# Will this change to a Trainium2 kernel pass its check?

The kernel runs 3 model parts in a row (ast, sdxl, stablelm) on the 8 cores of one Trainium2 chip. It is written with Tile and Bass and kept as a source tree under src/, which a build step joins into one file. The check builds it, runs it in the instruction-level simulator with the race detector on, and compares the outputs with a reference. The source before the change passes.

## The change

~~~diff
--- a/src/ast/config.py
+++ b/src/ast/config.py
@@ -1,9 +1,10 @@
-from src.common.shapes import CORES, PART
+from src.common.quad import AXES, FOUR
+from src.common.shapes import PART
 LAYERS = 2
 WIDTH = 768
 COLS = WIDTH // PART
 WHOLE = 1
-HIDDEN = 3072 // CORES // PART
+HIDDEN = 3072 // FOUR // PART
 WARM, WARM_UP, WARM_OUT, WARM_NORM, WARM_SUM = (12, 0), 13, 6, 8, 8
 GATHER_WAVES = 3
 EPS = "eps5"
@@ -16,8 +17,8 @@
     "ast_b_k": (None, PAIR),
     "ast_w_v": (None, None, PAIR),
     "ast_b_v": (None, PAIR),
-    "ast_w_up": (None, None, ALL),
-    "ast_b_up": (None, ALL),
-    "ast_w_down": (None, ALL, None),
+    "ast_w_up": (None, None, AXES),
+    "ast_b_up": (None, AXES),
+    "ast_w_down": (None, AXES, None),
 }
 
--- a/src/ast/mlp.py
+++ b/src/ast/mlp.py
@@ -3,19 +3,19 @@
 from src.common import mlp
 from src.common.banks import Banks
 from src.common.follow import Follow
-from src.common.gathered import Gathered
+from src.common.quad import Quad
 from src.common.products import Job
 from src.common.section import Section
 from src.common.shapes import PART
 from src.common.shares import Shares
 def follow(env, i, cols):
-    columns = Gathered(env, f"a{i}.2", cfg.COLS, cfg.GATHER_WAVES)
+    columns = Quad(env, f"a{i}.2", cfg.COLS, cfg.GATHER_WAVES)
     at = i * cfg.COLS
     return Follow(env, env.tile("a.x")[:], env.tile(f"a{i}.n2")[:], "work1", cfg.EPS, columns.mine, columns.size, lambda k: cols.col("g_m", at + k), lambda k: cols.col("b_m", at + k))
 def gather(env, i):
-    Gathered(env, f"a{i}.2", cfg.COLS, cfg.GATHER_WAVES).send()
+    Quad(env, f"a{i}.2", cfg.COLS, cfg.GATHER_WAVES).send()
 def forward(env, i, cols):
-    source, shares = Gathered(env, f"a{i}.2", cfg.COLS, cfg.GATHER_WAVES), Shares(env, f"a{i}", WAVES)
+    source, shares = Quad(env, f"a{i}.2", cfg.COLS, cfg.GATHER_WAVES), Shares(env, f"a{i}", WAVES)
     weight = env.tile(f"a{i}.wup")
     with Section(env, f"a{i}_mlp") as s:
         banks = Banks(env)
@@ -23,8 +23,7 @@
         hidden = mlp.Hidden(s, banks, env.tile(f"a{i}.hid"))
         jobs = []
         for m in range(cfg.HIDDEN):
-            bank = mlp.PAIRS[m]
-            jobs.append(Job(weight, slice(m * PART, (m + 1) * PART), bank, hidden.gelu(m, bank, cols.col("b_up", i * cfg.HIDDEN + m))))
+            jobs.append(Job(weight, slice(m * PART, (m + 1) * PART), m, hidden.gelu(m, m, cols.col("b_up", i * cfg.HIDDEN + m))))
         mlp.up(s, banks, source, cfg.COLS, jobs)
         mlp.down(s, banks, hidden, env.tile(f"a{i}.wdown"), cfg.HIDDEN, shares, cfg.HIDDEN)
 def send(env, i):
--- a/src/ast/plan.py
+++ b/src/ast/plan.py
@@ -1,5 +1,5 @@
 from src.ast import config as cfg
-from src.common import columns, gathered, shares
+from src.common import columns, gathered, quad, shares
 from src.common.arena import Buffer
 from src.common.heads import HALF
 from src.common.shapes import BF16, CORES, F32, HEAD, PART, SHARD
@@ -23,8 +23,8 @@
         Buffer(f"{a}.mf", [HEAD, CORES, 2, HALF], BF16, f"{a}.qkv", f"{a}.out"),
         Buffer(f"{a}.ms", [HEAD, CORES, HALF], BF16, f"{a}.qkv", f"{a}.out"),
         Buffer(f"{a}.n2", [SHARD, cfg.WIDTH], BF16, f"{a}.out", f"{a}.mnorm"),
-        *gathered.buffers(f"{a}.2", cfg.COLS, cfg.GATHER_WAVES, SHARD, f"{a}.out", f"{a}.up", f"{a}.qkv"),
-        Buffer(f"{a}.hid", [PART, cfg.HIDDEN, CORES * SHARD], BF16, f"{a}.up", f"{a}.up"),
+        *quad.buffers(f"{a}.2", cfg.COLS, cfg.GATHER_WAVES, f"{a}.out", f"{a}.up", f"{a}.qkv"),
+        Buffer(f"{a}.hid", [PART, cfg.HIDDEN, quad.TOKENS], BF16, f"{a}.up", f"{a}.up"),
         *shares.buffers(a, WAVES, f"{a}.mnorm", f"{a}.sum"),
     ]
 def buffers():
--- a/src/common/exchange.py
+++ b/src/common/exchange.py
@@ -2,6 +2,7 @@
 from concourse.libnrt import CoreAddress, get_dma_mask_from_physical, logical_to_physical_core_id
 from src.common.shapes import CORES
 EVERYONE = [list(range(CORES))]
+PEERS = {1: 0x000F, 2: 0x03F0, 3: 0xFC00}
 class Exchange:
     def __init__(self, env):
         self.env, self.last, self.sent = env, None, 0
@@ -19,6 +20,20 @@
         self.send([[pair] for pair in pairs], "repeat", "R p f -> S p R f")
     def swap(self, waves, settle=False):
         self.send(waves, "rearrange", "R p S f -> S p R f", settle)
+    def among_four(self, waves):
+        tc, targets = self.env.tc, [dst[:, 1:, :] for dst, _ in waves]
+        self.sent += 1
+        with tc.collective(replica_groups=EVERYONE, shared_outs=targets, sems=len(waves), stream=("four", self.sent)) as group:
+            for arm in tc.SwitchCoreId([mybir.EngineType.Pool]):
+                here = arm.logical - arm.logical % CORES
+                for arrived, (dst, source) in zip(group.sems, waves):
+                    for k, engines in PEERS.items():
+                        there = logical_to_physical_core_id(here + (arm.logical % CORES ^ k), arm.node_id_4)
+                        assert engines & get_dma_mask_from_physical(arm.pa.phys, there) == engines
+                        core = CoreAddress.from_physical(there)
+                        group.remote_dma(dst[:, k, :], source(k), remote_sem=arrived, pid=core.pnc, routing_id=core.rid, dma_engine_mask=engines)
+            for arrived, target in zip(group.sems, targets):
+                self.last = group.wait_inc(arrived, sum(engines.bit_count() for engines in PEERS.values()), acquire=[target])
     def on_first(self, work):
         for arm in self.env.tc.SwitchCoreId([mybir.EngineType.SP]):
             if arm.logical % CORES == 0:
--- a/src/common/mlp.py
+++ b/src/common/mlp.py
@@ -1,43 +1,42 @@
 from src.common import products
-from src.common.products import Job, pair, wide
+from src.common.products import Job
+from src.common.quad import FOUR, TOKENS
 from src.common.shapes import ACT, ALU, PART, SHARD
-PAIRS = (0, 2, 4, 6)
+BANKS = 8
 class Hidden:
     def __init__(self, s, banks, tile):
         self.s, self.env, self.banks, self.tile, self.ready = s, s.env, banks, tile, {}
     def block(self, m):
-        return wide(self.tile[:, m, :])
+        return self.tile[:, m, :]
     def gelu(self, m, bank, bias):
         def done(made):
-            token = self.s.do("act", self.env.nc.scalar.activation, self.block(m), pair(self.banks, bank, slice(0, PART)), ACT.Gelu_apprx_tanh, bias=bias, needs=(made,))
+            token = self.s.do("act", self.env.nc.scalar.activation, self.block(m), self.banks.flat(bank)[:, :TOKENS], ACT.Gelu_apprx_tanh, bias=bias, needs=(made,))
             self.ready[m] = (token,)
-            self.banks.release(bank, 2, token)
+            self.banks.release(bank, 1, token)
         return done
     def gate(self, m, bank, bias):
         def done(made):
             here, nc = self.block(m), self.env.nc
             needs = (made, *self.ready[m])
-            token = self.s.do("dve", nc.vector.scalar_tensor_tensor, out=here, in0=pair(self.banks, bank, slice(0, PART)), scalar=bias, in1=here, op0=ALU.add, op1=ALU.mult, needs=needs)
+            token = self.s.do("dve", nc.vector.scalar_tensor_tensor, out=here, in0=self.banks.flat(bank)[:, :TOKENS], scalar=bias, in1=here, op0=ALU.add, op1=ALU.mult, needs=needs)
             self.ready[m] = (token,)
-            self.banks.release(bank, 2, token)
+            self.banks.release(bank, 1, token)
         return done
 def up(s, banks, source, depth, jobs):
-    for first in range(0, len(jobs), len(PAIRS)):
+    for first in range(0, len(jobs), BANKS):
         rounds = [range(depth)] if first else source.rounds()
-        products.run(s, banks, source.group, jobs[first : first + len(PAIRS)], rounds, begun=None if first else s.env.stream.signal)
+        products.run(s, banks, source.tokens, jobs[first : first + BANKS], rounds, begun=None if first else s.env.stream.signal, pieces=1)
 def down(s, banks, hidden, weight, depth, shares, turn):
     env = s.env
     env.nc.scalar.preload_act_table_set(SOFTMAX_TABLE)
-    def moving(k, i):
-        return hidden.tile[:, k, i * products.PIECE : (i + 1) * products.PIECE]
     for c in range(sum(shares.waves)):
-        bank = PAIRS[(turn + c) % len(PAIRS)]
-        dst = shares.part(c).rearrange("p (i s) t -> p i s t", i=2)
-        def done(made, bank=bank, dst=dst, c=c):
-            src = pair(banks, bank, slice(0, PART)).rearrange("p i (s t) -> p i s t", t=SHARD)
+        bank = (turn + c) % BANKS
+        def done(made, bank=bank, c=c):
+            src = banks.flat(bank)[:, :TOKENS].rearrange("p (s t) -> p s t", t=SHARD)
             engine, copy = (("dve", env.nc.vector.tensor_copy), ("act", env.nc.scalar.copy))[c % 2]
-            token = s.do(engine, copy, dst, src, needs=(made,))
-            banks.release(bank, 2, token)
-        products.run(s, banks, moving, [Job(weight, slice(c * PART, (c + 1) * PART), bank, done)], [range(depth)], lambda k: hidden.ready[k])
+            banks.release(bank, 1, s.do(engine, copy, shares.part(c), src, needs=(made,)))
+        job = Job(weight, slice(c * PART, (c + 1) * PART), bank, done)
+        products.run(s, banks, lambda k, _: hidden.block(k), [job], [range(depth)], lambda k: hidden.ready[k], pieces=1)
 SOFTMAX_TABLE = "natural_log_exp_and_others"
+assert TOKENS == FOUR * SHARD
 
--- a/src/common/products.py
+++ b/src/common/products.py
@@ -6,16 +6,16 @@
     def __init__(self, weight, cols, bank, done):
         self.weight, self.cols, self.bank, self.done = weight, cols, bank, done
         self.rows = cols.stop - cols.start
-def run(s, banks, moving, jobs, rounds, ready=lambda k: (), beside=iter(()), begun=None):
+def run(s, banks, moving, jobs, rounds, ready=lambda k: (), beside=iter(()), begun=None, pieces=2):
     for part in rounds:
         last = part is rounds[-1]
         for job in jobs:
-            for i in (0, 1):
+            for i in range(pieces):
                 out = banks.flat(job.bank + i)[: job.rows, :PIECE]
                 for k in part:
                     begin, end = part is rounds[0] and k == part[0], last and k == part[-1]
                     needs = (*ready(k), *(banks.needs(job.bank + i) if begin else ()))
-                    made = s.matmul(out, job.weight[:, k, job.cols], moving(k, i), begin, end, needs, end and i == 1)
+                    made = s.matmul(out, job.weight[:, k, job.cols], moving(k, i), begin, end, needs, end and i == pieces - 1)
                     if begun and last:
                         begun = begun()
                 for other in itertools.islice(beside, 1):
--- /dev/null
+++ b/src/common/quad.py
@@ -0,0 +1,33 @@
+from src.common.arena import Buffer
+from src.common.shapes import BF16, PART, SHARD
+FOUR = 4
+TOKENS = FOUR * SHARD
+AXES = ("core_b", "hbm")
+def buffers(tag, cols, waves, first, last, free):
+    size = cols // waves
+    return [
+        b
+        for i in range(waves)
+        for b in (
+            Buffer(f"{tag}.qs{i}", [PART, size, SHARD], BF16, first, last),
+            Buffer(f"{tag}.q{i}", [PART, FOUR, size, SHARD], BF16, free, last),
+        )
+    ]
+class Quad:
+    def __init__(self, env, tag, cols, waves):
+        self.env, self.size, self.waves = env, cols // waves, waves
+        assert self.size * waves == cols
+        self.sent = [env.tile(f"{tag}.qs{i}") for i in range(waves)]
+        self.all = [env.tile(f"{tag}.q{i}") for i in range(waves)]
+    def mine(self, k):
+        return self.sent[k // self.size][:, k % self.size, :]
+    def send(self):
+        pairs = [(dst[:].rearrange("p s k t -> p s (k t)"), src[:].rearrange("p k t -> p (k t)")) for dst, src in zip(self.all, self.sent)]
+        self.env.exchange.among_four([(dst, lambda k, src=src: src) for dst, src in pairs])
+        for dst, src in pairs:
+            self.env.nc.vector.tensor_copy(dst[:, 0, :], src)
+    def rounds(self):
+        return [range(at, at + self.size) for at in range(0, self.size * self.waves, self.size)]
+    def tokens(self, k, _):
+        return self.all[k // self.size][:, :, k % self.size, :]
+
--- a/src/common/shares.py
+++ b/src/common/shares.py
@@ -1,15 +1,16 @@
 from src.common.arena import Buffer
 from src.common.banks import Banks
+from src.common.quad import FOUR
 from src.common.section import Section
-from src.common.shapes import ALU, BF16, CORES, PART, SHARD
+from src.common.shapes import ALU, BF16, PART, SHARD
 PER_BANK = 4
 def buffers(tag, waves, first, last):
     return [
         b
         for i, n in enumerate(waves)
         for b in (
-            Buffer(f"{tag}.part{i}", [PART, CORES, n, SHARD], BF16, first, last),
-            Buffer(f"{tag}.shares{i}", [PART, CORES * n * SHARD], BF16, first, last),
+            Buffer(f"{tag}.part{i}", [PART, FOUR * n * SHARD], BF16, first, last),
+            Buffer(f"{tag}.shares{i}", [PART, FOUR * n * SHARD], BF16, first, last),
         )
     ]
 class Shares:
@@ -20,33 +21,29 @@
     def part(self, c):
         for tile, n in zip(self.parts, self.waves):
             if c < n:
-                return tile[:, :, c, :]
+                return tile[:].rearrange("p (s c t) -> p s c t", c=n, t=SHARD)[:, :, c, :]
             c -= n
-    def wave(self, c):
-        return next(i for i in range(len(self.waves)) if c < sum(self.waves[: i + 1]))
     def send(self):
-        flat, waves = "p s c t -> p s (c t)", []
-        for dst, src in zip(self.shares, self.parts):
-            waves.append([(dst[:].rearrange("p (s f) -> p s f", s=CORES), src[:].rearrange(flat))])
-        self.env.exchange.swap(waves)
+        by_slot = "p (s f) -> p s f"
+        pairs = [(dst[:].rearrange(by_slot, s=FOUR), src[:].rearrange(by_slot, s=FOUR)) for dst, src in zip(self.shares, self.parts)]
+        self.env.exchange.among_four([(dst, lambda k, src=src: src[:, k, :]) for dst, src in pairs])
     def add(self, x, bias, follow, warm):
         env = self.env
         with Section(env, f"{self.tag}_sum") as s:
             banks, at, bank = Banks(env), 0, 0
             follow.begin(s, banks)
             s.warm(banks.flat(0), warm[0])
-            for tile, n in zip(self.shares, self.waves):
+            for part, tile, n in zip(self.parts, self.shares, self.waves):
                 for first in range(0, n, PER_BANK):
                     count = min(PER_BANK, n - first)
                     width = count * PART
                     out, here = banks.flat(bank)[:, :width], x[:, at : at + width]
                     s.matmul(out, env.tile("ones")[:1, :], bias[:, at : at + width], stop=False)
                     for j in range(count):
-                        starts = [(r * n + first + j) * SHARD for r in (CORES - 1, *range(CORES - 1))]
-                        pairs = [(tile[:, start : min(start + PART, tile.shape[1])], env.tile("ident")[:]) for start in starts]
-                        for i, (lhs, rhs) in enumerate(pairs):
-                            last = i == CORES - 1 and j == count - 1
-                            made = s.matmul(out[: lhs.shape[1], j * PART : (j + 1) * PART], lhs, rhs, False, last, mark=last)
+                        for r in (*range(FOUR - 1, 0, -1), 0):
+                            start, src = (r * n + first + j) * SHARD, tile if r else part
+                            lhs, last = src[:, start : min(start + PART, src.shape[1])], r == 0 and j == count - 1
+                            made = s.matmul(out[: lhs.shape[1], j * PART : (j + 1) * PART], lhs, env.tile("ident")[:], False, last, mark=last)
                     token = s.do("dve", env.nc.vector.tensor_tensor, out=here, in0=here, in1=out[:SHARD], op=ALU.add, needs=(made,))
                     follow.added(at, width, token)
                     at, bank = at + width, bank + 1
--- a/src/sdxl/config.py
+++ b/src/sdxl/config.py
@@ -1,4 +1,5 @@
-from src.common.shapes import CORES, HEAD, PART
+from src.common.quad import AXES, FOUR
+from src.common.shapes import HEAD, PART
 WIDTH = 1280
 NEXT_WIDTH = 2048
 COLS = WIDTH // PART
@@ -6,7 +7,7 @@
 MEM_COLS = 2048 // PART
 WHOLE = 2
 MINE = (WHOLE + 1) * HEAD
-HIDDEN = 5120 // CORES // PART
+HIDDEN = 5120 // FOUR // PART
 WARM, WARM_UP, WARM_OUT, WARM_NORM, WARM_SUM = 3, 11, 6, 8, 8
 GATHER_WAVES = 5
 EPS = "eps5"
@@ -14,10 +15,10 @@
 SHARDING = {
     **{f"sdxl_w_{n}": (None, PAIR) for n in ("q", "k", "v")},
     **{f"sdxl_w_{n}": (None, ALL) for n in ("ck", "cv")},
-    "sdxl_w_gate": (None, ALL),
-    "sdxl_b_gate": (ALL,),
-    "sdxl_w_up": (None, ALL),
-    "sdxl_b_up": (ALL,),
-    "sdxl_w_down": (ALL, None),
+    "sdxl_w_gate": (None, AXES),
+    "sdxl_b_gate": (AXES,),
+    "sdxl_w_up": (None, AXES),
+    "sdxl_b_up": (AXES,),
+    "sdxl_w_down": (AXES, None),
 }
 
--- a/src/sdxl/layer.py
+++ b/src/sdxl/layer.py
@@ -5,7 +5,8 @@
         ("s.wckv", lambda: weights.cross_memory(env)),
         ("s.wqkv", lambda: weights.qkv(env)),
         ("s.wof", lambda: weights.out(env)),
-        *((f"s.w{n}", lambda n=n: weights.plain(env, n)) for n in ("cq", "co", "gate", "up", "down")),
+        *((f"s.w{n}", lambda n=n: weights.plain(env, n)) for n in ("cq", "co", "down")),
+        *((f"s.w{n}{h}", lambda n=n, h=h: weights.half(env, n, h)) for h in (0, 1) for n in ("gate", "up")),
     ]
 def first_norm(env, cols):
     return attention.follow(env, cols, (env.tile("a.x")[:], env.tile("y0")[:]))
--- a/src/sdxl/mlp.py
+++ b/src/sdxl/mlp.py
@@ -1,7 +1,7 @@
 from src.common import mlp
 from src.common.banks import Banks
 from src.common.follow import Follow
-from src.common.gathered import Gathered
+from src.common.quad import Quad
 from src.common.products import Job
 from src.common.section import Section
 from src.common.shapes import PART
@@ -9,22 +9,21 @@
 from src.sdxl import config as cfg
 from src.sdxl.plan import WAVES
 def follow(env, cols):
-    columns = Gathered(env, "s.2", cfg.COLS, cfg.GATHER_WAVES)
+    columns = Quad(env, "s.2", cfg.COLS, cfg.GATHER_WAVES)
     return Follow(env, env.tile("s.x")[:], env.tile("s.n2")[:], "work0", cfg.EPS, columns.mine, columns.size, lambda k: cols.col("g_m", k), lambda k: cols.col("b_m", k))
 def gather(env):
-    Gathered(env, "s.2", cfg.COLS, cfg.GATHER_WAVES).send()
+    Quad(env, "s.2", cfg.COLS, cfg.GATHER_WAVES).send()
 def forward(env, cols):
-    source, shares = Gathered(env, "s.2", cfg.COLS, cfg.GATHER_WAVES), Shares(env, "s", WAVES)
-    gate, lin = env.tile("s.wgate"), env.tile("s.wup")
+    source, shares = Quad(env, "s.2", cfg.COLS, cfg.GATHER_WAVES), Shares(env, "s", WAVES)
+    per = cfg.HIDDEN // 2
     with Section(env, "s_mlp") as s:
         banks = Banks(env)
         s.warm(banks.flat(0), cfg.WARM_UP)
-        hidden = mlp.Hidden(s, banks, env.tile("s.hid"))
-        jobs = []
+        hidden, jobs = mlp.Hidden(s, banks, env.tile("s.hid")), []
         for m in range(cfg.HIDDEN):
-            at, columns = mlp.PAIRS[2 * m % 4], slice(m * PART, (m + 1) * PART)
-            jobs.append(Job(gate, columns, at, hidden.gelu(m, at, cols.col("b_gate", m))))
-            jobs.append(Job(lin, columns, at + 2, hidden.gate(m, at + 2, cols.col("b_up", m))))
+            bank, columns = 2 * m % mlp.BANKS, slice(m % per * PART, (m % per + 1) * PART)
+            jobs.append(Job(env.tile(f"s.wgate{m // per}"), columns, bank, hidden.gelu(m, bank, cols.col("b_gate", m))))
+            jobs.append(Job(env.tile(f"s.wup{m // per}"), columns, bank + 1, hidden.gate(m, bank + 1, cols.col("b_up", m))))
         mlp.up(s, banks, source, cfg.COLS, jobs)
         mlp.down(s, banks, hidden, env.tile("s.wdown"), cfg.HIDDEN, shares, 2 * cfg.HIDDEN)
 def send(env):
--- a/src/sdxl/plan.py
+++ b/src/sdxl/plan.py
@@ -1,4 +1,4 @@
-from src.common import columns, gathered, shares
+from src.common import columns, gathered, quad, shares
 from src.common.arena import Buffer
 from src.common.heads import HALF
 from src.common.shapes import BF16, CORES, F32, HEAD, PART, SHARD
@@ -41,17 +41,17 @@
         Buffer("s.wqkv", [PART, cfg.COLS, 3 * cfg.MINE], BF16, "a1.up", "s.qkv"),
         Buffer("s.wof", [PART, CORES, cfg.WIDTH], BF16, "s.qkv", "s.out"),
         Buffer("s.wos", [HEAD, CORES // 2, cfg.WIDTH], BF16, "s.qkv", "s.out"),
-        Buffer("s.wgate", [PART, cfg.COLS, cfg.HIDDEN * PART], BF16, "s.out", "s.up"),
-        Buffer("s.wup", [PART, cfg.COLS, cfg.HIDDEN * PART], BF16, "s.out", "s.up"),
-        Buffer("s.wdown", [PART, cfg.HIDDEN, cfg.WIDTH], BF16, "s.out", "s.up"),
+        *(Buffer(f"s.wgate{h}", [PART, cfg.COLS, cfg.HIDDEN // 2 * PART], BF16, stage, "s.up") for h, stage in enumerate(("s.out", "s.cross"))),
+        *(Buffer(f"s.wup{h}", [PART, cfg.COLS, cfg.HIDDEN // 2 * PART], BF16, stage, "s.up") for h, stage in enumerate(("s.out", "s.cross"))),
+        Buffer("s.wdown", [PART, cfg.HIDDEN, cfg.WIDTH], BF16, "s.up", "s.up"),
         Buffer("s.n1", [SHARD, cfg.WIDTH], BF16, "a1.sum", "s.norm"),
         *gathered.buffers("s.1", cfg.COLS, cfg.GATHER_WAVES, SHARD, "a1.sum", "s.qkv", "a1.mnorm"),
         *(Buffer(f"s.mu{u}", [HEAD, CORES, HALF], BF16, "s.qkv", "s.out") for u in range(2 * cfg.WHOLE + 1)),
         Buffer("s.mf", [PART, CORES, 2, HALF], BF16, "s.attn", "s.out"),
         Buffer("s.ms", [HEAD, CORES, HALF], BF16, "s.attn", "s.out"),
         Buffer("s.n2", [SHARD, cfg.WIDTH], BF16, "s.cout", "s.mnorm"),
-        *gathered.buffers("s.2", cfg.COLS, cfg.GATHER_WAVES, SHARD, "s.cout", "s.up", "s.cross"),
-        Buffer("s.hid", [PART, cfg.HIDDEN, CORES * SHARD], BF16, "s.up", "s.up"),
+        *quad.buffers("s.2", cfg.COLS, cfg.GATHER_WAVES, "s.cout", "s.up", "s.cross"),
+        Buffer("s.hid", [PART, cfg.HIDDEN, quad.TOKENS], BF16, "s.up", "s.up"),
         *shares.buffers("s", WAVES, "s.mnorm", "s.sum"),
         Buffer("y1", [SHARD, cfg.NEXT_WIDTH], BF16, "s.sum", "s.publish"),
         Buffer("y1.all", [SHARD, CORES - 1, cfg.WIDTH], BF16, "s.sum", "l.attn"),
--- a/src/sdxl/weights.py
+++ b/src/sdxl/weights.py
@@ -25,6 +25,9 @@
     return [(by_pair[0], view[:size]), (by_pair[1], view[size + HEAD :]), (env.tile("s.wos")[:], view[size : size + HEAD])]
 def plain(env, name):
     return [(env.tile(f"s.w{name}")[:], env.ins[f"sdxl_w_{name}"].rearrange(BY_BLOCK, p=PART))]
+def half(env, name, h):
+    width = cfg.HIDDEN // 2 * PART
+    return [(env.tile(f"s.w{name}{h}")[:], env.ins[f"sdxl_w_{name}"].rearrange(BY_BLOCK, p=PART)[:, :, h * width : (h + 1) * width])]
 class Vectors(Columns):
     def __init__(self, env):
         super().__init__(env, "s", COLUMNS)
~~~

## Review

The change replaces the MLP's eight-core gathers and swaps by exchanges among four cores with remote_dma and splits the SDXL gate and up weights into halves. First the axes: beside core_b and hbm, which mesh names do PAIR and ALL stand for in the source?

~~~text
$ grep -rnE 'core_[a-z]\b|"hbm"|PAIR\b|ALL\b|Mesh|SHARDING' src
src/main.py:24:    return {**ast_config.SHARDING, **sdxl_config.SHARDING, **stablelm_config.SHARDING}
src/sdxl/config.py:13:PAIR, ALL = ("core_a", "core_b"), ("core_a", "core_b", "hbm")
src/sdxl/config.py:14:SHARDING = {
src/sdxl/config.py:15:    **{f"sdxl_w_{n}": (None, PAIR) for n in ("q", "k", "v")},
src/sdxl/config.py:16:    **{f"sdxl_w_{n}": (None, ALL) for n in ("ck", "cv")},
src/sdxl/config.py:17:    "sdxl_w_gate": (None, ALL),
src/sdxl/config.py:18:    "sdxl_b_gate": (ALL,),
src/sdxl/config.py:19:    "sdxl_w_up": (None, ALL),
src/sdxl/config.py:20:    "sdxl_b_up": (ALL,),
src/sdxl/config.py:21:    "sdxl_w_down": (ALL, None),
src/ast/config.py:10:PAIR, ALL = ("core_a", "core_b"), ("core_a", "core_b", "hbm")
src/ast/config.py:11:SHARDING = {
src/ast/config.py:12:    "ast_x": (ALL, None),
src/ast/config.py:13:    "ast_w_q": (None, None, PAIR),
src/ast/config.py:14:    "ast_b_q": (None, PAIR),
src/ast/config.py:15:    "ast_w_k": (None, None, PAIR),
src/ast/config.py:16:    "ast_b_k": (None, PAIR),
src/ast/config.py:17:    "ast_w_v": (None, None, PAIR),
src/ast/config.py:18:    "ast_b_v": (None, PAIR),
src/ast/config.py:19:    "ast_w_up": (None, None, ALL),
src/ast/config.py:20:    "ast_b_up": (None, ALL),
src/ast/config.py:21:    "ast_w_down": (None, ALL, None),
src/stablelm/config.py:12:ALL = ("core_a", "core_b", "hbm")
src/stablelm/config.py:13:SHARDING = {
src/stablelm/config.py:14:    **{f"stablelm_w_{n}": (None, ALL) for n in ("q", "k", "v", "o")},
src/stablelm/config.py:15:    **{f"stablelm_b_{n}": (ALL,) for n in ("q", "k", "v")},
~~~

The grep showed ALL as core_a, core_b, hbm and PAIR as core_a, core_b, so AXES shards over the last two axes, a set of four ranks with one core_a. Next src/main.py: where do the buffers, stages and weight loads go?

~~~text
$ cat -n src/main.py | sed -n '1,80p'
1	from contextlib import ExitStack
2	from src import schedule
3	from src.ast import config as ast_config
4	from src.ast import layer as ast_layer
5	from src.ast import plan as ast_plan
6	from src.common import consts, heads, mlp, units
7	from src.common.arena import Arena, Buffer
8	from src.common.env import Env
9	from src.common.exchange import Exchange
10	from src.common.norm import WORK
11	from src.common.shapes import F32, PART
12	from src.common.stream import Stream
13	from src.schedule import FIRST, LAST, STAGES
14	from src.sdxl import config as sdxl_config
15	from src.sdxl import layer as sdxl_layer
16	from src.sdxl import plan as sdxl_plan
17	from src.sdxl import weights as sdxl_weights
18	from src.stablelm import config as stablelm_config
19	from src.stablelm import layer as stablelm_layer
20	from src.stablelm import plan as stablelm_plan
21	from src.stablelm import weights as stablelm_weights
22	SBUF_BYTES = 212_800
23	def input_shard_spec():
24	    return {**ast_config.SHARDING, **sdxl_config.SHARDING, **stablelm_config.SHARDING}
25	def all_buffers():
26	    return [
27	        *consts.buffers(FIRST, LAST),
28	        *heads.buffers(FIRST, LAST),
29	        *units.buffers(FIRST, LAST),
30	        *(Buffer(f"work{i}", [PART, WORK], F32, FIRST, LAST) for i in (0, 1)),
31	        *ast_plan.buffers(),
32	        *sdxl_plan.buffers(),
33	        *stablelm_plan.buffers(),
34	    ]
35	def tile_stack_ast_sdxl_stablelm_kernel(tc, ins, outs):
36	    with ExitStack() as stack:
37	        env = Env(tc, ins, outs)
38	        env.arena = Arena(tc, stack, all_buffers(), STAGES, SBUF_BYTES)
39	        env.exchange, env.stream = Exchange(env), Stream(env)
40	        tc.nc.scalar.preload_act_table_set(mlp.SOFTMAX_TABLE)
41	        s_cols, l_cols = sdxl_weights.Vectors(env), stablelm_weights.Vectors(env)
42	        work = {
43	            **ast_layer.stages(env, lambda: sdxl_layer.first_norm(env, s_cols)),
44	            **sdxl_layer.stages(env, s_cols, lambda: stablelm_layer.first_norm(env, l_cols)),
45	            **stablelm_layer.stages(env, l_cols),
46	        }
47	        schedule.run(env, work, [*ast_layer.loads(env), *sdxl_layer.loads(env), *stablelm_layer.loads(env)])
~~~

The lines of src/main.py showed that all buffers go to one Arena with SBUF_BYTES 212,800 and that schedule.run is given the stages as a dict and the loads as one list. Next src/schedule.py: which stage starts each load, in which order?

~~~text
$ cat -n src/schedule.py | sed -n '1,80p'
1	STAGES = (
2	    ["setup", "a0.norm", "a.vectors", "a0.qkv", "a0.attn", "s.vectors", "l.vectors", "a0.out", "a0.mnorm", "a0.up", "a0.down", "s.columns", "a0.sum"]
3	    + ["a1.norm", "s.memory", "a1.qkv", "a1.attn", "a1.out", "a1.mnorm", "a1.up", "a1.down", "a1.sum"]
4	    + ["s.norm", "s.heads", "l.tables", "s.qkv", "s.attn", "s.out", "a.publish", "s.cross", "s.cout", "s.mnorm", "s.up", "s.down", "s.sum"]
5	    + ["l.norm", "s.publish", "l.qkv", "l.attn", "l.out", "l.end"]
6	)
7	FIRST, LAST = STAGES[0], STAGES[-1]
8	def run(env, work, loads):
9	    assert set(work) == set(STAGES), set(work) ^ set(STAGES)
10	    for stage in STAGES:
11	        before = env.stream.signals
12	        with env.nc.named_scope(stage):
13	            work[stage]()
14	            for name, make in loads:
15	                if env.arena.buffers[name].first == stage:
16	                    env.stream.load(name.replace(".", "_"), make(), env.stream.signals if env.stream.signals > before else 0)
~~~

schedule.py runs a stage's work before its loads. Next src/common/stream.py: on which queue, behind which signals and with which waits do weight loads run, and what does signal() count?

~~~text
$ cat -n src/common/stream.py | sed -n '1,60p'
1	RING = 8
2	class Stream:
3	    def __init__(self, env):
4	        self.env, self.turn, self.signals = env, 0, 0
5	        self.ring = [env.tc.alloc_semaphore(f"stream{i}") for i in range(RING)]
6	        self.go = env.tc.alloc_semaphore("stream_go")
7	    def signal(self):
8	        self.env.nc.tensor.sem_inc(self.go, 1)
9	        self.signals += 1
10	    def load(self, name, loads, behind):
11	        queue, arrived = self.env.nc.sync, self.ring[self.turn % RING]
12	        self.turn += 1
13	        tiles = {view.tensor.name: self.env.arena.by_tensor[view.tensor.name] for view, _ in loads}
14	        with self.env.tc.tile_critical(name="load_" + name, done={(arrived, 16 * len(loads)): [t[:] for t in tiles.values()]}):
15	            if behind:
16	                queue.wait_ge(self.go, behind)
17	            for view, source in loads:
18	                queue.dma_start(out=view, in_=source).then_inc(arrived, 16)
~~~

Those lines showed stream.load as a section on nc.sync, behind the go count when behind is nonzero. Next src/sdxl/plan.py: which buffers live through s.out, s.cross and s.up, and which columns and waves does it set?

~~~text
$ cat -n src/sdxl/plan.py | sed -n '1,70p'
1	from src.common import columns, gathered, shares
2	from src.common.arena import Buffer
3	from src.common.heads import HALF
4	from src.common.shapes import BF16, CORES, F32, HEAD, PART, SHARD
5	from src.sdxl import config as cfg
6	COLUMNS = 6 * cfg.COLS + 2 * cfg.HIDDEN
7	WAVES = (4, 3, 2, 1)
8	def memory():
9	    each = cfg.WIDTH // CORES
10	    return [
11	        Buffer("s.wckv", [PART, cfg.MEM_COLS, 2 * each], BF16, "a0.up", "s.memory"),
12	        Buffer("s.memr", [PART, cfg.MEM_COLS * PART], BF16, "a0.up", "s.memory"),
13	        Buffer("s.mem", [PART, cfg.MEM_COLS, PART], BF16, "s.memory", "s.memory"),
14	        Buffer("s.kv", [PART, 2 * each], BF16, "s.memory", "a1.qkv"),
15	        Buffer("s.keys", [PART, CORES, each], BF16, "a0.up", "s.heads"),
16	        Buffer("s.values", [PART, CORES, each], BF16, "a0.up", "s.heads"),
17	        Buffer("s.ck", [HEAD + 1, 2, cfg.COLS, cfg.MEM], BF16, "s.heads", "s.cross"),
18	        Buffer("s.cv", [PART, 2 * cfg.COLS, HEAD + 1], BF16, "s.heads", "s.cross"),
19	    ]
20	def cross():
21	    pairs = cfg.WIDTH // PART
22	    return [
23	        Buffer("s.wcq", [PART, cfg.COLS, cfg.WIDTH], BF16, "s.qkv", "s.cross"),
24	        Buffer("s.wco", [PART, cfg.COLS, cfg.WIDTH], BF16, "s.out", "s.cout"),
25	        Buffer("s.cn", [SHARD, cfg.WIDTH], BF16, "s.out", "s.cross"),
26	        Buffer("s.ch", [PART, cfg.COLS, SHARD], BF16, "s.out", "s.cross"),
27	        Buffer("s.cq", [HEAD + 1, 2, pairs, SHARD], BF16, "s.cross", "s.cross"),
28	        Buffer("s.cneg", [SHARD, 2 * pairs], BF16, "s.cross", "s.cross"),
29	        Buffer("s.cp", [PART, 2, pairs, SHARD], BF16, "s.cross", "s.cross"),
30	        Buffer("s.crinv", [SHARD, 2 * pairs], F32, "s.cross", "s.cross"),
31	        Buffer("s.cmix", [SHARD, 2 * pairs, HEAD], BF16, "s.cross", "s.cross"),
32	        *(Buffer(f"s.cm{h}", [PART, cfg.COLS // 2, SHARD], BF16, "s.cross", "s.cout") for h in (0, 1)),
33	    ]
34	def buffers():
35	    return [
36	        *columns.buffers("s", COLUMNS, "s.vectors", "s.columns", "s.sum"),
37	        *(Buffer(f"s.{n}", [1, cfg.WIDTH], BF16, "s.vectors", "s.sum") for n in ("bo", "bco", "bdown")),
38	        *memory(),
39	        *cross(),
40	        Buffer("s.x", [SHARD, cfg.WIDTH], F32, "s.norm", "s.sum"),
41	        Buffer("s.wqkv", [PART, cfg.COLS, 3 * cfg.MINE], BF16, "a1.up", "s.qkv"),
42	        Buffer("s.wof", [PART, CORES, cfg.WIDTH], BF16, "s.qkv", "s.out"),
43	        Buffer("s.wos", [HEAD, CORES // 2, cfg.WIDTH], BF16, "s.qkv", "s.out"),
44	        Buffer("s.wgate", [PART, cfg.COLS, cfg.HIDDEN * PART], BF16, "s.out", "s.up"),
45	        Buffer("s.wup", [PART, cfg.COLS, cfg.HIDDEN * PART], BF16, "s.out", "s.up"),
46	        Buffer("s.wdown", [PART, cfg.HIDDEN, cfg.WIDTH], BF16, "s.out", "s.up"),
47	        Buffer("s.n1", [SHARD, cfg.WIDTH], BF16, "a1.sum", "s.norm"),
48	        *gathered.buffers("s.1", cfg.COLS, cfg.GATHER_WAVES, SHARD, "a1.sum", "s.qkv", "a1.mnorm"),
49	        *(Buffer(f"s.mu{u}", [HEAD, CORES, HALF], BF16, "s.qkv", "s.out") for u in range(2 * cfg.WHOLE + 1)),
50	        Buffer("s.mf", [PART, CORES, 2, HALF], BF16, "s.attn", "s.out"),
51	        Buffer("s.ms", [HEAD, CORES, HALF], BF16, "s.attn", "s.out"),
52	        Buffer("s.n2", [SHARD, cfg.WIDTH], BF16, "s.cout", "s.mnorm"),
53	        *gathered.buffers("s.2", cfg.COLS, cfg.GATHER_WAVES, SHARD, "s.cout", "s.up", "s.cross"),
54	        Buffer("s.hid", [PART, cfg.HIDDEN, CORES * SHARD], BF16, "s.up", "s.up"),
55	        *shares.buffers("s", WAVES, "s.mnorm", "s.sum"),
56	        Buffer("y1", [SHARD, cfg.NEXT_WIDTH], BF16, "s.sum", "s.publish"),
57	        Buffer("y1.all", [SHARD, CORES - 1, cfg.WIDTH], BF16, "s.sum", "l.attn"),
58	    ]
~~~

The change moves s.wdown in src/sdxl/plan.py to first stage s.up, while schedule.py runs a stage's work before its loads. Which stage calls mlp.forward, before or after that load?

~~~text
$ cat -n src/sdxl/layer.py | sed -n '1,50p'
1	from src.common import publish
2	from src.sdxl import attention, config as cfg, cross, memory, mlp, weights
3	def loads(env):
4	    return [
5	        ("s.wckv", lambda: weights.cross_memory(env)),
6	        ("s.wqkv", lambda: weights.qkv(env)),
7	        ("s.wof", lambda: weights.out(env)),
8	        *((f"s.w{n}", lambda n=n: weights.plain(env, n)) for n in ("cq", "co", "gate", "up", "down")),
9	    ]
10	def first_norm(env, cols):
11	    return attention.follow(env, cols, (env.tile("a.x")[:], env.tile("y0")[:]))
12	def stages(env, cols, next_norm):
13	    return {
14	        "s.vectors": lambda: cols.load(),
15	        "s.columns": lambda: cols.turn(),
16	        "s.memory": lambda: memory.make(env),
17	        "s.heads": lambda: memory.spread(env),
18	        "s.norm": lambda: (attention.gather(env), enter(env, env.tile("y0"))),
19	        "s.qkv": lambda: attention.attend(env),
20	        "s.attn": lambda: attention.send(env),
21	        "s.out": lambda: attention.out(env, cols),
22	        "s.cross": lambda: cross.attend(env),
23	        "s.cout": lambda: cross.out(env, cols),
24	        "s.mnorm": lambda: mlp.gather(env),
25	        "s.up": lambda: mlp.forward(env, cols),
26	        "s.down": lambda: mlp.send(env),
27	        "s.sum": lambda: mlp.add(env, next_norm()),
28	        "s.publish": lambda: publish.rows(env, env.outs[1], env.tile("y1")[:, : cfg.WIDTH], env.tile("y1.all")[:]),
29	    }
30	def enter(env, before):
31	    x, width = env.tile("s.x"), before.shape[1]
32	    env.nc.vector.tensor_copy(x[:, :width], before[:])
33	    env.nc.vector.tensor_copy(x[:, width:], before[:, : cfg.WIDTH - width])
~~~

Stage s.up calls mlp.forward, and schedule.py lines 13 to 16 put the s.wdown load after it, so the reader may be traced first. In src/sdxl/mlp.py, on the reader's side: is mlp.down inside that same forward?

~~~text
$ cat -n src/sdxl/mlp.py | sed -n '10,34p'
10	from src.sdxl.plan import WAVES
11	def follow(env, cols):
12	    columns = Gathered(env, "s.2", cfg.COLS, cfg.GATHER_WAVES)
13	    return Follow(env, env.tile("s.x")[:], env.tile("s.n2")[:], "work0", cfg.EPS, columns.mine, columns.size, lambda k: cols.col("g_m", k), lambda k: cols.col("b_m", k))
14	def gather(env):
15	    Gathered(env, "s.2", cfg.COLS, cfg.GATHER_WAVES).send()
16	def forward(env, cols):
17	    source, shares = Gathered(env, "s.2", cfg.COLS, cfg.GATHER_WAVES), Shares(env, "s", WAVES)
18	    gate, lin = env.tile("s.wgate"), env.tile("s.wup")
19	    with Section(env, "s_mlp") as s:
20	        banks = Banks(env)
21	        s.warm(banks.flat(0), cfg.WARM_UP)
22	        hidden = mlp.Hidden(s, banks, env.tile("s.hid"))
23	        jobs = []
24	        for m in range(cfg.HIDDEN):
25	            at, columns = mlp.PAIRS[2 * m % 4], slice(m * PART, (m + 1) * PART)
26	            jobs.append(Job(gate, columns, at, hidden.gelu(m, at, cols.col("b_gate", m))))
27	            jobs.append(Job(lin, columns, at + 2, hidden.gate(m, at + 2, cols.col("b_up", m))))
28	        mlp.up(s, banks, source, cfg.COLS, jobs)
29	        mlp.down(s, banks, hidden, env.tile("s.wdown"), cfg.HIDDEN, shares, 2 * cfg.HIDDEN)
30	def send(env):
31	    Shares(env, "s", WAVES).send()
32	def add(env, follow):
33	    Shares(env, "s", WAVES).add(env.tile("s.x")[:], env.tile("s.bdown")[:], follow, warm=(cfg.WARM_SUM, cfg.WARM_NORM))
~~~

Line 29 of src/sdxl/mlp.py reads s.wdown inside forward, ahead of its load. How do the libraries meet a tile read with no earlier write, in the simulator's bad read checks?

~~~text
$ grep -rnE 'uninit|unwritten|never written|before (it is|any|being) writ|not been written|without a (prior )?write|no (earlier|prior) write' lib/concourse
(library or docs, not printed)
~~~

By the comment at bass_interp_rust.pyi lines 461 to 463, a read raises, with check_uninitialized_reads at its default True, unless the same tensor wrote those bytes last. For s.wdown and the AST layer's like: in which lines of src are wdown buffers planned, loaded and read, and is there another writer?

~~~text
$ grep -rnE 'wdown|"down"|w_down' src
src/sdxl/config.py:21:    "sdxl_w_down": (ALL, None),
src/sdxl/layer.py:8:        *((f"s.w{n}", lambda n=n: weights.plain(env, n)) for n in ("cq", "co", "gate", "up", "down")),
src/sdxl/mlp.py:29:        mlp.down(s, banks, hidden, env.tile("s.wdown"), cfg.HIDDEN, shares, 2 * cfg.HIDDEN)
src/sdxl/plan.py:46:        Buffer("s.wdown", [PART, cfg.HIDDEN, cfg.WIDTH], BF16, "s.out", "s.up"),
src/ast/config.py:21:    "ast_w_down": (None, ALL, None),
src/ast/layer.py:4:    parts = (("wpair", weights.qkv), ("wof", weights.out), ("wup", weights.up), ("wdown", weights.down))
src/ast/layer.py:18:        for name, stage in (("norm", attention.gather), ("attn", attention.send), ("mnorm", mlp.gather), ("down", mlp.send)):
src/ast/mlp.py:29:        mlp.down(s, banks, hidden, env.tile(f"a{i}.wdown"), cfg.HIDDEN, shares, cfg.HIDDEN)
src/ast/plan.py:19:        Buffer(f"{a}.wdown", [PART, cfg.HIDDEN, cfg.WIDTH], BF16, mlp, f"{a}.up"),
src/ast/weights.py:23:    return [(env.tile(f"a{i}.wdown")[:], env.ins["ast_w_down"][i].rearrange("(k p) c -> p k c", p=PART))]
~~~

The src grep over wdown and w_down shows loads only through src/sdxl/layer.py line 8 for s.wdown, read at src/sdxl/mlp.py line 29. Next src/common/products.py, for PSUM: how is PIECE set, beside the 4 times SHARD columns the new blocks read?

~~~text
$ cat -n src/common/products.py | sed -n '1,30p'
1	import itertools
2	from src.common.gathered import GROUP
3	from src.common.shapes import SHARD
4	PIECE = GROUP * SHARD
5	class Job:
6	    def __init__(self, weight, cols, bank, done):
7	        self.weight, self.cols, self.bank, self.done = weight, cols, bank, done
8	        self.rows = cols.stop - cols.start
9	def run(s, banks, moving, jobs, rounds, ready=lambda k: (), beside=iter(()), begun=None):
10	    for part in rounds:
11	        last = part is rounds[-1]
12	        for job in jobs:
13	            for i in (0, 1):
14	                out = banks.flat(job.bank + i)[: job.rows, :PIECE]
15	                for k in part:
16	                    begin, end = part is rounds[0] and k == part[0], last and k == part[-1]
17	                    needs = (*ready(k), *(banks.needs(job.bank + i) if begin else ()))
18	                    made = s.matmul(out, job.weight[:, k, job.cols], moving(k, i), begin, end, needs, end and i == 1)
19	                    if begun and last:
20	                        begun = begun()
21	                for other in itertools.islice(beside, 1):
22	                    other()
23	            if last:
24	                job.done(made)
25	def pair(banks, bank, rows):
26	    return banks.view(bank, 2)[rows, :, :PIECE]
27	def wide(ap):
28	    return ap.rearrange("p (i n) -> p i n", n=PIECE)
~~~

PIECE is GROUP times SHARD, GROUP unseen. Next src/ast/plan.py, whose stages come first in time: which spans do the doubled AST weights take?

~~~text
$ cat -n src/ast/plan.py | sed -n '1,60p'
1	from src.ast import config as cfg
2	from src.common import columns, gathered, shares
3	from src.common.arena import Buffer
4	from src.common.heads import HALF
5	from src.common.shapes import BF16, CORES, F32, HEAD, PART, SHARD
6	FIRST_COLUMNS = cfg.LAYERS * 2 * cfg.COLS
7	COLUMNS = cfg.LAYERS * (2 * cfg.COLS + 3 + cfg.HIDDEN)
8	WAVES = (2, 2, 2)
9	def layer(i):
10	    a = f"a{i}"
11	    before, early = (("setup", "setup"), ("a0.sum", "a0.mnorm"))[i]
12	    first, attn, mlp = (("setup", "a0.qkv", "a0.qkv"), ("a0.qkv", "a1.qkv", "a1.qkv"))[i]
13	    return [
14	        Buffer(f"{a}.wpair", [PART, cfg.COLS, 3, 3 * HEAD], BF16, first, f"{a}.qkv"),
15	        Buffer(f"{a}.wqkv", [PART, cfg.COLS, 3, 2 * HEAD], BF16, before, f"{a}.qkv"),
16	        Buffer(f"{a}.wof", [HEAD, CORES, cfg.WIDTH], BF16, attn, f"{a}.out"),
17	        Buffer(f"{a}.wos", [HEAD, CORES // 2, cfg.WIDTH], BF16, attn, f"{a}.out"),
18	        Buffer(f"{a}.wup", [PART, cfg.COLS, cfg.HIDDEN * PART], BF16, mlp, f"{a}.up"),
19	        Buffer(f"{a}.wdown", [PART, cfg.HIDDEN, cfg.WIDTH], BF16, mlp, f"{a}.up"),
20	        Buffer(f"{a}.n1", [SHARD, cfg.WIDTH], BF16, before, f"{a}.norm"),
21	        *gathered.buffers(f"{a}.1", cfg.COLS, cfg.GATHER_WAVES, SHARD, before, f"{a}.qkv", early),
22	        *(Buffer(f"{a}.mu{u}", [HEAD, CORES, HALF], BF16, f"{a}.qkv", f"{a}.out") for u in range(2 * cfg.WHOLE + 1)),
23	        Buffer(f"{a}.mf", [HEAD, CORES, 2, HALF], BF16, f"{a}.qkv", f"{a}.out"),
24	        Buffer(f"{a}.ms", [HEAD, CORES, HALF], BF16, f"{a}.qkv", f"{a}.out"),
25	        Buffer(f"{a}.n2", [SHARD, cfg.WIDTH], BF16, f"{a}.out", f"{a}.mnorm"),
26	        *gathered.buffers(f"{a}.2", cfg.COLS, cfg.GATHER_WAVES, SHARD, f"{a}.out", f"{a}.up", f"{a}.qkv"),
27	        Buffer(f"{a}.hid", [PART, cfg.HIDDEN, CORES * SHARD], BF16, f"{a}.up", f"{a}.up"),
28	        *shares.buffers(a, WAVES, f"{a}.mnorm", f"{a}.sum"),
29	    ]
30	def buffers():
31	    return [
32	        *columns.buffers("a1st", FIRST_COLUMNS, "setup", "setup", "a1.norm"),
33	        *columns.buffers("a", COLUMNS, "setup", "a0.qkv", "a1.sum"),
34	        Buffer("a.bo", [1, cfg.LAYERS, cfg.WIDTH], BF16, "setup", "a1.out"),
35	        Buffer("a.bdown", [1, cfg.LAYERS, cfg.WIDTH], BF16, "setup", "a1.sum"),
36	        Buffer("a.xin", [SHARD, cfg.WIDTH], BF16, "setup", "setup"),
37	        Buffer("a.x", [SHARD, cfg.WIDTH], F32, "setup", "a1.sum"),
38	        Buffer("y0", [SHARD, cfg.WIDTH], BF16, "a1.sum", "a.publish"),
39	        Buffer("y0.all", [SHARD, CORES - 1, cfg.WIDTH], BF16, "a.publish", "s.cross"),
40	        *(b for i in range(cfg.LAYERS) for b in layer(i)),
41	    ]
~~~

a{i}.wdown starts at its mlp stage, before a{i}.up. In src/common/mlp.py: does mlp.down issue the matmul reads of the s.wdown tile inside the s_mlp section, with any wait beyond hidden.ready?

~~~text
$ cat -n src/common/mlp.py | sed -n '24,43p'
24	def up(s, banks, source, depth, jobs):
25	    for first in range(0, len(jobs), len(PAIRS)):
26	        rounds = [range(depth)] if first else source.rounds()
27	        products.run(s, banks, source.group, jobs[first : first + len(PAIRS)], rounds, begun=None if first else s.env.stream.signal)
28	def down(s, banks, hidden, weight, depth, shares, turn):
29	    env = s.env
30	    env.nc.scalar.preload_act_table_set(SOFTMAX_TABLE)
31	    def moving(k, i):
32	        return hidden.tile[:, k, i * products.PIECE : (i + 1) * products.PIECE]
33	    for c in range(sum(shares.waves)):
34	        bank = PAIRS[(turn + c) % len(PAIRS)]
35	        dst = shares.part(c).rearrange("p (i s) t -> p i s t", i=2)
36	        def done(made, bank=bank, dst=dst, c=c):
37	            src = pair(banks, bank, slice(0, PART)).rearrange("p i (s t) -> p i s t", t=SHARD)
38	            engine, copy = (("dve", env.nc.vector.tensor_copy), ("act", env.nc.scalar.copy))[c % 2]
39	            token = s.do(engine, copy, dst, src, needs=(made,))
40	            banks.release(bank, 2, token)
41	        products.run(s, banks, moving, [Job(weight, slice(c * PART, (c + 1) * PART), bank, done)], [range(depth)], lambda k: hidden.ready[k])
42	SOFTMAX_TABLE = "natural_log_exp_and_others"
~~~

The lines of src/common/mlp.py show down passing its weight to products.run with hidden.ready as the ready argument, inside s_mlp; products.py line 17 adds the bank's needs. What does the check report for the changed kernel?

## Verdict

1. The change splits s.wgate and s.wup into halves, moves the MLP's eight-core exchanges to four cores, and moves the first stage of s.wdown from s.out to s.up.
2. Before: schedule.py lines 13 to 16 run a stage's work, then its loads. The load of s.wdown was therefore traced at s.out, ahead of the reads at s.up, and its tile_critical done entry (stream.py line 14) ordered those reads.
3. Now: sdxl/layer.py line 25 runs mlp.forward at s.up; sdxl/mlp.py line 29 reads s.wdown inside s_mlp. The load follows in trace order, so Tile likely makes it wait for the reads. mlp.py line 41 gives the matmuls hidden.ready waits and none for the weight. The grep over src showed one load path for s.wdown.
4. Outcome: the down matmuls read bytes that hold nothing or another tensor's data; with check_uninitialized_reads at its default True, bass_interp_rust.pyi lines 461 to 463 have such a read raise. The AST layer escapes: a{i}.wdown starts at a0.qkv or a1.qkv.
5. Slots: quad sends and receives agree, slot k holding core c XOR k. AXES matches groups with one core_a.
6. Still open: the mask assertion in among_four, GROUP in PIECE, bank releases, and SBUF totals (no sum was worked). The weight read ahead of its load weighs most.

Forecast: bad read.

## The check

~~~text
tile_stack_ast_sdxl_stablelm.py: 47 modules, 1858 lines
E   concourse.bass_interp.WorkerFailure: Worker process crashed during simulation: 1 (exit code 1), 2 (exit code 1), 3 (exit code 1), 4 (exit code 1), 5 (exit code 1), 6 (exit code 1), 7 (exit code 1), 8 (exit code 1)
E   Worker 1 raised RuntimeError: Attempt to read data for sbuf tensor s_wdown_30005 (id: 183) accessed memory that's potentially conflicting with
E     - s_wcq_20721 (debug: Some(OpDebugInfo(OpDebugInfoData { op_name: None, tensorizer_id: None, filename: Some("tile_stack_ast_sdxl_stablelm.py"), lineno: Some(77), bass_funcname: Some("common_arena__Arena.tile"), kernel_name: Some("test_tile_stack_ast_sdxl_stablelm:timed_kernel/s.qkv"), 
E     - s_n2_21874 (debug: Some(OpDebugInfo(OpDebugInfoData { op_name: None, tensorizer_id: None, filename: Some("tile_stack_ast_sdxl_stablelm.py"), lineno: Some(77), bass_funcname: Some("common_arena__Arena.tile"), kernel_name: Some("test_tile_stack_ast_sdxl_stablelm:timed_kernel/s.cout"), 
E    [len(self.mem_ids) = 219]
E   caused by RuntimeError: in instruction I-30008: OpDebugInfo(OpDebugInfoData { op_name: None, tensorizer_id: None, filename: Some("tile_stack_ast_sdxl_stablelm.py"), lineno: Some(147), bass_funcname: Some("common_section__Section.matmul"), kernel_name: Some("test_tile_stack_ast_sdxl_stablelm:timed_kernel/s.up"), 
E   (The other workers' errors are in this exception's `raised`, and on stderr.)
1 failed
~~~

## Finding the cause

The check named s_wdown_30005 read at s.up in Section.matmul over bytes last held by s_wcq and s_n2, as the missing earlier load would give. In the changed src/sdxl/plan.py: which line sets its first stage, and what else lives at s.cout?

~~~text
$ cat -n src/sdxl/plan.py | sed -n '20,58p'
20	def cross():
21	    pairs = cfg.WIDTH // PART
22	    return [
23	        Buffer("s.wcq", [PART, cfg.COLS, cfg.WIDTH], BF16, "s.qkv", "s.cross"),
24	        Buffer("s.wco", [PART, cfg.COLS, cfg.WIDTH], BF16, "s.out", "s.cout"),
25	        Buffer("s.cn", [SHARD, cfg.WIDTH], BF16, "s.out", "s.cross"),
26	        Buffer("s.ch", [PART, cfg.COLS, SHARD], BF16, "s.out", "s.cross"),
27	        Buffer("s.cq", [HEAD + 1, 2, pairs, SHARD], BF16, "s.cross", "s.cross"),
28	        Buffer("s.cneg", [SHARD, 2 * pairs], BF16, "s.cross", "s.cross"),
29	        Buffer("s.cp", [PART, 2, pairs, SHARD], BF16, "s.cross", "s.cross"),
30	        Buffer("s.crinv", [SHARD, 2 * pairs], F32, "s.cross", "s.cross"),
31	        Buffer("s.cmix", [SHARD, 2 * pairs, HEAD], BF16, "s.cross", "s.cross"),
32	        *(Buffer(f"s.cm{h}", [PART, cfg.COLS // 2, SHARD], BF16, "s.cross", "s.cout") for h in (0, 1)),
33	    ]
34	def buffers():
35	    return [
36	        *columns.buffers("s", COLUMNS, "s.vectors", "s.columns", "s.sum"),
37	        *(Buffer(f"s.{n}", [1, cfg.WIDTH], BF16, "s.vectors", "s.sum") for n in ("bo", "bco", "bdown")),
38	        *memory(),
39	        *cross(),
40	        Buffer("s.x", [SHARD, cfg.WIDTH], F32, "s.norm", "s.sum"),
41	        Buffer("s.wqkv", [PART, cfg.COLS, 3 * cfg.MINE], BF16, "a1.up", "s.qkv"),
42	        Buffer("s.wof", [PART, CORES, cfg.WIDTH], BF16, "s.qkv", "s.out"),
43	        Buffer("s.wos", [HEAD, CORES // 2, cfg.WIDTH], BF16, "s.qkv", "s.out"),
44	        *(Buffer(f"s.wgate{h}", [PART, cfg.COLS, cfg.HIDDEN // 2 * PART], BF16, stage, "s.up") for h, stage in enumerate(("s.out", "s.cross"))),
45	        *(Buffer(f"s.wup{h}", [PART, cfg.COLS, cfg.HIDDEN // 2 * PART], BF16, stage, "s.up") for h, stage in enumerate(("s.out", "s.cross"))),
46	        Buffer("s.wdown", [PART, cfg.HIDDEN, cfg.WIDTH], BF16, "s.up", "s.up"),
47	        Buffer("s.n1", [SHARD, cfg.WIDTH], BF16, "a1.sum", "s.norm"),
48	        *gathered.buffers("s.1", cfg.COLS, cfg.GATHER_WAVES, SHARD, "a1.sum", "s.qkv", "a1.mnorm"),
49	        *(Buffer(f"s.mu{u}", [HEAD, CORES, HALF], BF16, "s.qkv", "s.out") for u in range(2 * cfg.WHOLE + 1)),
50	        Buffer("s.mf", [PART, CORES, 2, HALF], BF16, "s.attn", "s.out"),
51	        Buffer("s.ms", [HEAD, CORES, HALF], BF16, "s.attn", "s.out"),
52	        Buffer("s.n2", [SHARD, cfg.WIDTH], BF16, "s.cout", "s.mnorm"),
53	        *quad.buffers("s.2", cfg.COLS, cfg.GATHER_WAVES, "s.cout", "s.up", "s.cross"),
54	        Buffer("s.hid", [PART, cfg.HIDDEN, quad.TOKENS], BF16, "s.up", "s.up"),
55	        *shares.buffers("s", WAVES, "s.mnorm", "s.sum"),
56	        Buffer("y1", [SHARD, cfg.NEXT_WIDTH], BF16, "s.sum", "s.publish"),
57	        Buffer("y1.all", [SHARD, CORES - 1, cfg.WIDTH], BF16, "s.sum", "l.attn"),
58	    ]
~~~

Where is the go count raised: which stages signal, so that a load at s.cout or s.mnorm has a count to wait behind?

~~~text
$ grep -rnE 'stream\.signal|\.signal\b|begun' src
src/sdxl/attention.py:26:        products.run(s, banks, source.group, [job(0, 4), job(1, 6), job(2, 2)], source.rounds(), begun=env.stream.signal)
src/sdxl/weights.py:39:        env.stream.load("s_vectors", self.loads + rows, env.stream.signals)
src/schedule.py:11:        before = env.stream.signals
src/schedule.py:16:                    env.stream.load(name.replace(".", "_"), make(), env.stream.signals if env.stream.signals > before else 0)
src/common/products.py:9:def run(s, banks, moving, jobs, rounds, ready=lambda k: (), beside=iter(()), begun=None, pieces=2):
src/common/products.py:19:                    if begun and last:
src/common/products.py:20:                        begun = begun()
src/common/mlp.py:28:        products.run(s, banks, source.tokens, jobs[first : first + BANKS], rounds, begun=None if first else s.env.stream.signal, pieces=1)
src/common/rows.py:19:                env.stream.signal()
src/ast/attention.py:36:        products.run(s, banks, source.group, jobs, source.rounds(), begun=env.stream.signal)
src/build.py:179:    order, begun = [], set()
src/build.py:182:        begun.add(name)
src/build.py:185:            if x not in begun and (x in m.strong or not any(needs(x, y, set()) for y in begun - set(order))):
src/build.py:190:        if name not in begun:
src/stablelm/weights.py:18:        env.stream.load("l_vectors", self.loads + rotary.sources(env), env.stream.signals)
~~~

Next the sizes: which values do SHARD, HEAD, CORES, MEM, WORK and GROUP have?

~~~text
$ grep -rnE '^(SHARD|HEAD|CORES|PART|WORK|GROUP|HALF|MEM|.*\bSHARD\b.*=|MEM[, ].*=).*' src
src/sdxl/cross.py:23:    src = out[:, : PER * SHARD].rearrange("p (j t) -> p j t", t=SHARD)
src/sdxl/cross.py:33:            env.nc.tensor.matmul(scores[:SHARD, j, :], lhsT=q[:HEAD, n % 2, n // 2, :], rhs=key(env, n)[:HEAD], start=True, stop=True)
src/sdxl/cross.py:41:            env.nc.tensor.matmul(row[:1, j, :], lhsT=neg[:, n : n + 1], rhs=env.tile("ident")[:SHARD, :SHARD], start=True, stop=True)
src/sdxl/cross.py:55:    sums = out[:SHARD, :, : PER * (HEAD + 1)].rearrange("p i (j e) -> p i j e", e=HEAD + 1)
src/sdxl/config.py:6:MEM = 128
src/sdxl/config.py:7:MEM_COLS = 2048 // PART
src/sdxl/config.py:15:SHARDING = {
src/common/norm.py:4:WORK = 64
src/common/publish.py:6:            queue.dma_start(out=out[:SHARD, :], in_=mine),
src/common/publish.py:7:            queue.dma_start(out=out[SHARD:, :].rearrange("(r p) c -> p r c", p=SHARD), in_=others),
src/common/arena.py:64:GROUPS = {"wide": (0, 2), "one": (4, 5, 6, 7)}
src/common/shares.py:47:                    token = s.do("dve", env.nc.vector.tensor_tensor, out=here, in0=here, in1=out[:SHARD], op=ALU.add, needs=(made,))
src/common/rows.py:12:            s.matmul(out, env.tile("ones")[:1, :SHARD], bias[:, at : at + size], stop=False)
src/common/gathered.py:3:GROUP = 4
src/common/shapes.py:2:CORES = 8
src/common/shapes.py:3:PART = 128
src/common/shapes.py:5:SHARD = TOKENS // CORES
src/common/shapes.py:6:HEAD = 64
src/common/heads.py:5:HALF = SHARD // 2
src/ast/config.py:12:SHARDING = {
src/stablelm/config.py:6:HEADS = 32 // CORES
src/stablelm/config.py:13:SHARDING = {
~~~

Signals come from mlp.up, from two attention files and from src/common/rows.py line 19; line 46 of plan.py sets s.wdown to s.up, while s.wcq ends at s.cross. When does rows.py signal?

~~~text
$ cat -n src/common/rows.py | sed -n '1,40p'
1	from src.common.banks import Banks
2	from src.common.section import Section
3	from src.common.shapes import ALU, SHARD, even_pieces
4	def project(env, name, x, early, late, bias, follow, warm, go=False):
5	    cuts = even_pieces(x.shape[1], 512)
6	    with Section(env, name) as s:
7	        banks = Banks(env)
8	        follow.begin(s, banks)
9	        outs = [banks.flat(i)[:SHARD, :size] for i, (_, size) in enumerate(cuts)]
10	        s.warm(banks.flat(0), warm[0])
11	        for out, (at, size) in zip(outs, cuts):
12	            s.matmul(out, env.tile("ones")[:1, :SHARD], bias[:, at : at + size], stop=False)
13	        for out, (at, size) in zip(outs, cuts):
14	            s.accumulate(out, [(lhs, rows[:, at : at + size]) for lhs, rows in early], start=False, stop=False, mark=False)
15	        for out, (at, size) in zip(outs, cuts):
16	            made = s.accumulate(out, [(lhs, rows[:, at : at + size]) for lhs, rows in late], start=False)
17	            here = x[:, at : at + size]
18	            if go and at == 0:
19	                env.stream.signal()
20	            follow.added(at, size, s.do("dve", env.nc.vector.tensor_tensor, out=here, in0=here, in1=out, op=ALU.add, needs=(made,)))
21	        s.warm(banks.flat(7), warm[1])
22	        follow.end()
~~~

What is TOKENS in src/common/shapes.py, on which SHARD rests?

~~~text
$ grep -rnE . src/common/shapes.py
1:from concourse import mybir
2:CORES = 8
3:PART = 128
4:TOKENS = 768
5:SHARD = TOKENS // CORES
6:HEAD = 64
7:BF16 = mybir.dt.bfloat16
8:F32 = mybir.dt.float32
9:ALU = mybir.AluOpType
10:ACT = mybir.ActivationFunctionType
11:AXIS = mybir.AxisListType
12:def blocks(total, size):
13:    return [(at, min(size, total - at)) for at in range(0, total, size)]
14:def even_pieces(total, most):
15:    count = -(-total // most)
16:    while total % count:
17:        count += 1
18:    return blocks(total, total // count)
~~~

Who in src/sdxl calls the rows module and with which tiles: does the s.cout section use the signal?

~~~text
$ grep -rnE 'output\.|rows\.|s\.cm|s_cout|Section\(' src/sdxl
src/sdxl/cross.py:52:    nc, weights, rinv, mixed = env.nc, env.tile("s.cp"), env.tile("s.crinv"), env.tile("s.cmix")
src/sdxl/cross.py:68:    nc.scalar.copy(env.tile(f"s.cm{half}")[:], turned[:])
src/sdxl/cross.py:82:    early, late = ([(env.tile(f"s.cm{h}")[:, j, :], weight[:, h * PER + j, :]) for j in range(PER)] for h in (0, 1))
src/sdxl/cross.py:83:    output.project(env, "s_cross_out", env.tile("s.x")[:], early, late, env.tile("s.bco")[:], mlp.follow(env, cols), warm=(0, cfg.WARM_NORM))
src/sdxl/mlp.py:19:    with Section(env, "s_mlp") as s:
src/sdxl/plan.py:31:        Buffer("s.cmix", [SHARD, 2 * pairs, HEAD], BF16, "s.cross", "s.cross"),
src/sdxl/plan.py:32:        *(Buffer(f"s.cm{h}", [PART, cfg.COLS // 2, SHARD], BF16, "s.cross", "s.cout") for h in (0, 1)),
src/sdxl/attention.py:20:    with Section(env, "s_attention") as s:
src/sdxl/attention.py:60:    rows.project(env, "s_out", env.tile("s.x")[:], early, late, env.tile("s.bo")[:], cross.follow(env, cols), warm=(cfg.WARM_OUT, cfg.WARM_NORM), go=True)
~~~

The lines of src/sdxl/cross.py give s_cross_out no go, so rows.py raises no count there and a load at s.cout waits behind none; shapes.py gives SHARD as 768 // 8. Does the kernel pass once s.wdown starts at s.cout, ahead of its reads?

The message names s_wdown read by Section.matmul in s.up over bytes last written through s_wcq and s_n2. The change set the first stage of s.wdown to s.up at src/sdxl/plan.py line 46. schedule.py lines 13 to 16 run work[stage]() and then issue the loads whose first stage is that stage. mlp.forward is the work of s.up and reads s.wdown in s_mlp through mlp.down, so the load comes after the reads and nothing fills the tile for them. The tile lies on bytes of buffers whose spans ended before s.up: s.wcq ends at s.cross and s.n2 at s.mnorm. With first stage s.cout the load is traced two stages ahead of s.up, after s.wcq has ended.

~~~diff
--- a/src/sdxl/plan.py
+++ b/src/sdxl/plan.py
@@ -43,7 +43,7 @@
         Buffer("s.wos", [HEAD, CORES // 2, cfg.WIDTH], BF16, "s.qkv", "s.out"),
         *(Buffer(f"s.wgate{h}", [PART, cfg.COLS, cfg.HIDDEN // 2 * PART], BF16, stage, "s.up") for h, stage in enumerate(("s.out", "s.cross"))),
         *(Buffer(f"s.wup{h}", [PART, cfg.COLS, cfg.HIDDEN // 2 * PART], BF16, stage, "s.up") for h, stage in enumerate(("s.out", "s.cross"))),
-        Buffer("s.wdown", [PART, cfg.HIDDEN, cfg.WIDTH], BF16, "s.up", "s.up"),
+        Buffer("s.wdown", [PART, cfg.HIDDEN, cfg.WIDTH], BF16, "s.cout", "s.up"),
         Buffer("s.n1", [SHARD, cfg.WIDTH], BF16, "a1.sum", "s.norm"),
         *gathered.buffers("s.1", cfg.COLS, cfg.GATHER_WAVES, SHARD, "a1.sum", "s.qkv", "a1.mnorm"),
         *(Buffer(f"s.mu{u}", [HEAD, CORES, HALF], BF16, "s.qkv", "s.out") for u in range(2 * cfg.WHOLE + 1)),
~~~

The bad read of s.wdown should go away because its load precedes the s_mlp reads and Tile orders them. The SBUF plan likely stays within 212,800 bytes, since the 25,600 bytes of s.wcq end at s.cross. The check likely passes; the arena's new placement is the remaining risk.

~~~text
tile_stack_ast_sdxl_stablelm.py: 47 modules, 1858 lines
Relative error of output 0 in the simulator: 3.856e-03
Relative error of output 1 in the simulator: 4.675e-03
Relative error of output 2 in the simulator: 4.691e-03
1 passed
~~~

## Why

In the changed src/sdxl/plan.py, s.wdown has the first stage s.up. src/schedule.py runs a stage's work before its loads, and the work of s.up is mlp.forward, whose mlp.down passes s.wdown to the matmuls of section s_mlp. The load was thus traced after those reads. The check reported a Section.matmul in s.up reading s_wdown over memory potentially conflicting with s_wcq and s_n2, whose spans end at s.cross and s.mnorm. Changing that one line to s.cout, with the rest of the change kept, made the check pass, so the runs isolate the first stage set there.

In these runs s.wdown held with a first stage ahead of its reading stage s.up (s.out before the change, s.cout in the fix), and failed with s.up itself.

Read before the verdict: src/main.py:1-80, src/schedule.py:1-80, src/common/stream.py:1-60, src/sdxl/plan.py:1-70, src/sdxl/layer.py:1-50, src/sdxl/mlp.py:10-34, src/common/products.py:1-30, src/ast/plan.py:1-60, src/common/mlp.py:24-43.
